# Will this change to a Trainium2 kernel pass its check?

The kernel runs 3 model parts in a row (pe, gru, lumina) on the 8 cores of one Trainium2 chip. It is written with Tile and Bass and kept as a source tree under src/, which a build step joins into one file. The check builds it, runs it in the instruction-level simulator with the race detector on, and compares the outputs with a reference. The source before the change passes.

## The change

~~~diff
--- /dev/null
+++ b/src/common/first.py
@@ -0,0 +1,19 @@
+from concourse import mybir
+from concourse.libnrt import get_dma_mask_from_physical, logical_to_physical_core_id
+from concourse.replica_groups import CoreAddress
+from src.common.exchange import ALL
+CORES, NODE = 8, 128
+def route(core):
+    rank = core % CORES
+    there = logical_to_physical_core_id(core - rank, 0)
+    return rank, CoreAddress.from_physical(there), get_dma_mask_from_physical(logical_to_physical_core_id(core, 0), there)
+def to_first(tc, sends, wholes, stream):
+    total = len(sends) * sum(bin(route(core)[2]).count("1") for core in range(CORES))
+    with tc.collective(replica_groups=ALL, shared_outs=wholes, sems=1, stream=stream) as cc:
+        for arm in tc.SwitchCoreId([mybir.EngineType.Pool], n=NODE):
+            rank, first, mask = route(arm.logical)
+            for place, source in sends:
+                cc.remote_dma(place(rank), source, remote_sem=cc.sems[0], pid=first.pnc, routing_id=first.rid, dma_engine_mask=mask)
+            if rank == 0:
+                cc.wait_inc(cc.sems[0], total, acquire=wholes)
+
--- a/src/gru/out.py
+++ b/src/gru/out.py
@@ -41,8 +41,10 @@
 def buffer(nc):
     return nc.dram_tensor("y1_all", [c.STEPS * 128, c.D], BF)
 def sends(t, buf):
-    out = [(buf[0:512, :], t["gyp"][:, :], "R (t i) f -> S (t R i) f", {"t": 4})]
+    rows = buf[:, :].rearrange("(t r i) f -> r t i f", t=c.STEPS, r=8)
+    out = [(lambda rank: rows[rank, 0:4], t["gyp"][:, :])]
     for g in range(2):
-        out.append((buf[512:768, c.OUT_W * g : c.OUT_W * g + c.OUT_W], t["gyl"][32 * g : 32 * g + 32, :], "R (t i) f -> S (t R i) f", {"t": 2}))
+        cols = slice(c.OUT_W * g, c.OUT_W * g + c.OUT_W)
+        out.append((lambda rank, cols=cols: rows[rank, 4:6, :, cols], t["gyl"][32 * g : 32 * g + 32, :]))
     return out
 
--- a/src/pe/out.py
+++ b/src/pe/out.py
@@ -3,9 +3,11 @@
 def buffers(nc):
     return nc.dram_tensor("y0_g", [c.ROWS - c.FIRST, c.D], BF), nc.dram_tensor("y0_e", [c.FIRST, c.D], BF)
 def sends_g(t, buf):
-    return [(buf[:, :], t["y_g"][:, :], "R (t i) f -> S (t R i) f", {"t": 6})]
+    place = lambda rank: buf[:, :].rearrange("(t r i) f -> r t i f", t=6, r=8)[rank]
+    return [(place, t["y_g"][:, :])]
 def sends_e(t, buf):
-    return [(buf[:, :], t["y_e"][:, :], "R (n m) f -> S (R m) (n f)", {"n": 2})]
+    place = lambda rank: buf[:, :].rearrange("(r m) (n f) -> r n m f", r=8, n=2)[rank]
+    return [(place, t["y_e"][:, :])]
 def store(nc, bufs, out, here):
     return (nc.sync.dma_start(out=out[c.FIRST :, :], in_=bufs[0][:, :], cond=here),
             nc.sync.dma_start(out=out[0 : c.FIRST, :], in_=bufs[1][:, :], cond=here))
--- a/src/schedule.py
+++ b/src/schedule.py
@@ -1,6 +1,7 @@
 from src.common import exchange, order
 from src.common.arena import BF, Arena
 from src.common.consts import Consts
+from src.common.first import to_first
 from src.common.stream import Stream
 from src.gru import out as gru_out
 from src.gru import section as gru_section
@@ -38,10 +39,10 @@
     every = mod.gather(tc, t)
     mlp_section.section(tc, a, t, k, ins, stream, tk, every)
     y0, y1 = pe_out.buffers(nc), gru_out.buffer(nc)
-    exchange.publish(tc, pe_out.sends_g(t, y0[0]), [y0[0][:, :]])
+    to_first(tc, pe_out.sends_g(t, y0[0]), [y0[0][:, :]], "y0")
     exchange.gather(tc, t["hn_all"][:, :, :, :], t["hn_own"][:, :, :], "R p q i -> S p R q i", hold=True,
                     body=lambda: gru_section.section(tc, a, t, k, ins, stream, tk, every))
-    exchange.publish(tc, pe_out.sends_e(t, y0[1]) + gru_out.sends(t, y1), [y0[1][:, :], y1[:, :]])
+    to_first(tc, pe_out.sends_e(t, y0[1]) + gru_out.sends(t, y1), [y0[1][:, :], y1[:, :]], "y1")
     sections.attend(tc, a, t, k, stream, tk)
     exchange.scatter(tc, [(t["lrecv"][:, :, :, :], t["lsend"][:, :, :, :])], "R p n S i -> S p n R i")
     sections.project(tc, a, t, k, stream, tk)
~~~

## Review

The change replaces exchange.publish by hand-written remote_dma collectives, each of which announces its arrivals on one semaphore in the arms of rank 0. The first question is how src/schedule.py orders the stages around both calls, which tiles the sends read, and where pe_out.store comes later.

~~~text
$ cat -n src/schedule.py | sed -n '1,70p'
1	from src.common import exchange, order
2	from src.common.arena import BF, Arena
3	from src.common.consts import Consts
4	from src.common.stream import Stream
5	from src.gru import out as gru_out
6	from src.gru import section as gru_section
7	from src.gru.plan import PLAN as GRU_PLAN
8	from src.lumina import mod, sections
9	from src.lumina import out as l_out
10	from src.lumina.plan import EARLY as LUMINA_EARLY
11	from src.lumina.plan import PLAN as LUMINA_PLAN
12	from src.pe import attention_true_max, back, front, load, mlp_section, qkv
13	from src.pe import out as pe_out
14	from src.pe.plan import PLAN as PE_PLAN
15	def run(tc, ins, outs):
16	    nc = tc.nc
17	    pid = nc.sync.partition_id()
18	    a = Arena(nc)
19	    k = Consts(tc, a)
20	    t = a.place(PE_PLAN)
21	    a.place(LUMINA_EARLY)
22	    a.place(GRU_PLAN)
23	    a.place(LUMINA_PLAN)
24	    load.own_rows(nc, t, ins, nc.scalar.partition_id())
25	    nc.vector.memset(t["ones"][:, :], 1.0)
26	    nc.vector.memset(t["V"][:, :, 64:128], 1.0)
27	    k.early(nc)
28	    qkv.frame(nc, t)
29	    stream = Stream(tc)
30	    def before_mix():
31	        tk = front.section(tc, a, t, k, ins, stream)
32	        tc.no_sync_barrier()
33	        attention_true_max.again(tc, a, t, k)
34	        k.late(nc)
35	        return tk
36	    tk = exchange.scatter(tc, [(t["recv_g"][:, :, :], t["send_g"][:, :, :]), (t["recv_e"][:, :, :], t["send_e"][:, :, :])], body=before_mix)
37	    back.section(tc, a, t, k, ins, stream, tk)
38	    every = mod.gather(tc, t)
39	    mlp_section.section(tc, a, t, k, ins, stream, tk, every)
40	    y0, y1 = pe_out.buffers(nc), gru_out.buffer(nc)
41	    exchange.publish(tc, pe_out.sends_g(t, y0[0]), [y0[0][:, :]])
42	    exchange.gather(tc, t["hn_all"][:, :, :, :], t["hn_own"][:, :, :], "R p q i -> S p R q i", hold=True,
43	                    body=lambda: gru_section.section(tc, a, t, k, ins, stream, tk, every))
44	    exchange.publish(tc, pe_out.sends_e(t, y0[1]) + gru_out.sends(t, y1), [y0[1][:, :], y1[:, :]])
45	    sections.attend(tc, a, t, k, stream, tk)
46	    exchange.scatter(tc, [(t["lrecv"][:, :, :, :], t["lsend"][:, :, :, :])], "R p n S i -> S p n R i")
47	    sections.project(tc, a, t, k, stream, tk)
48	    arrived = exchange.gather(tc, t["lh2_all"][:, :, :, :], t["lh2_own"][:, :, :], "R p q i -> S p R q i")
49	    for store in (*pe_out.store(nc, y0, outs[0], pid == 0), nc.sync.dma_start(out=outs[1][:, :], in_=y1[:, :], cond=pid == 0)):
50	        order.behind(tc, store, arrived, "output stores run beside lumina's MLP, not beside its exchanges")
51	    sections.feed_forward(tc, a, t, k, stream, tk)
52	    exchange.scatter(tc, [(t["lpr"][:, u, :], t[f"lps{u}"][:, :]) for u in range(2)], "R (S i) f -> S (R i) f")
53	    sections.finish(tc, a, t, k)
54	    l_out.send(tc, t)
55	    l_out.store(nc, t, outs[2])
~~~

Lines 41 and 44 publish y0 and y1, and lines 49-50 store them from rank 0's buffers behind arrived, which the gather of line 48 returns. How does exchange.publish order its sends, which barrier or stream does it use, and what is ALL?

~~~text
$ cat -n src/common/exchange.py | sed -n '1,80p'
1	ALL = [list(range(8))]
2	def nothing():
3	    return None
4	def scatter(tc, pairs, pattern="R p S f -> S p R f", body=nothing):
5	    with tc.collective(replica_groups=ALL, shared_outs=[r for r, _ in pairs], sems=len(pairs)) as cc:
6	        made = body()
7	        for (recv, send), sem in zip(pairs, cc.sems):
8	            n = cc.remote_dma_broadcast_einops(recv, send, remote_sem=sem, rearrange=pattern)
9	            cc.wait_inc(sem, n, acquire=[recv])
10	    return made
11	def gather(tc, recv, send, pattern="R p f -> S p R f", hold=False, body=nothing):
12	    with tc.collective(replica_groups=ALL, shared_outs=[recv], sems=1) as cc:
13	        body()
14	        n = cc.remote_dma_broadcast_einops(recv, send, remote_sem=cc.sems[0], repeat=pattern)
15	        return cc.wait_inc(cc.sems[0], n, acquire=[recv], block_collective=hold)
16	def publish(tc, sends, wholes, stream="outputs"):
17	    with tc.collective(replica_groups=ALL, shared_outs=wholes, sems=1, stream=stream) as cc:
18	        n = 0
19	        for recv, send, pattern, sizes in sends:
20	            n += cc.remote_dma_broadcast_einops(recv, send, remote_sem=cc.sems[0], repeat=pattern, sizes=sizes)
21	        cc.wait_inc(cc.sems[0], n, acquire=wholes)
~~~

Publish used remote_dma_broadcast_einops with the returned count n, awaited on each core, on stream "outputs" (lines 16-21); the new code splits that into streams "y0" and "y1" and announces its arrivals in the arms of rank 0 alone. Where are collective, remote_dma, wait_inc, SwitchCoreId and the mask and address helpers defined in the library?

~~~text
$ grep -rnE 'def (collective|remote_dma\w*|wait_inc|SwitchCoreId|get_dma_mask_from_physical|logical_to_physical_core_id|from_physical|_?switch_core\w*|remote_dma_broadcast_einops)\b|class (CoreAddress|Collective\w*|\w*Switch\w*)' lib/concourse
(library or docs, not printed)
~~~

The grep pointed to tile.py lines 727, 952, 1108, 2266 and 2623, and to libnrt.py lines 201 and 702. What does tile.py say of wait_inc and of its semaphore, acquire and block_collective, and of a wait placed under a core-id switch?

~~~text
$ cat -n lib/concourse/tile.py | sed -n '715,794p'
(library or docs, not printed)
~~~

What does collective in tile.py line 2266 promise about stream, sems, entry and exit barriers, and semaphore reuse between collectives?

~~~text
$ cat -n lib/concourse/tile.py | sed -n '2266,2345p'
(library or docs, not printed)
~~~

Tile.py lines 756-760 let the arms of a core-id switch declare unequal counts for one slot: what depends on it inside an arm goes by that arm's count, and what comes after the join by the greatest, to which the join lifts the rest; lines 2337-2341 say that slots come from the context's ring, and that every distinct stream costs a further set of barrier semaphores for the same groups (two sets with alternate_barrier_sems). What does remote_dma demand of addresses, mask, shapes and ready signals, and how much does one send increment the semaphore?

~~~text
$ cat -n lib/concourse/tile.py | sed -n '1100,1150p'
(library or docs, not printed)
~~~

Tile.py lines 1108-1139 show that remote_dma goes to gpsimd with the slot, and that the entry barrier wait comes from _entry_barrier_wait_once; the increment per send was not shown. How does that helper behave within switch arms, what does the join pad, and what does the slot ring do when a different stream takes the slot again?

~~~text
$ grep -rnE '_entry_barrier_wait_once|_waited_on_every_path|pads? the|other streams?|another stream|different streams?|increments? (of|per|by)|per engine|num_engines|bit_count|popcount' lib/concourse/tile.py
(library or docs, not printed)
~~~

The increment per send is still open. What does the stub bass_core_rust.pyi, which the earlier grep pointed to at line 242, say of gpsimd remote_dma: accepted shapes, increments per engine of the mask, and self sends?

~~~text
$ cat -n lib/concourse/bass_core_rust.pyi | sed -n '235,302p'
(library or docs, not printed)
~~~

The stub lines 242-254 gave only argument types; the grep pointed to tile.py line 646, which speaks of one increment per engine in a point-to-point send's masks, to 1416-1426 for the entry wait, and 2574. What are the class rules of that text on counts, ordering across streams, and slots of the ring?

~~~text
$ cat -n lib/concourse/tile.py | sed -n '620,699p'
(library or docs, not printed)
~~~

Tile.py lines 623-627 give a collective in another stream, for the same groups, barrier semaphores and a token of its own, and order it against the others only by a shared ring slot, a shared kept semaphore or the DMA queues both use; 643-648 count, for a local_sem= slot, as many increments for a point-to-point send as its masks taken together have engines. Open hazards: padded count on ranks 1-7, self-send mask, source shapes and reuse of y_g, y_e, gyp, gyl. Where in src/ do these tiles and any SwitchCoreId stand?

~~~text
$ grep -rnE 'SwitchCoreId|get_dma_mask|CoreAddress|\bcc?\.remote_dma\(|"(y_g|y_e|gyp|gyl)"|OUT_W\b.*=|STEPS\b.*= ?[0-9]|\b(FIRST|ROWS)\b.*= ?[0-9]|stream=|remote_dma_c|no_sync_barrier|TileContext\(' src
src/pe/config.py:1:ROWS, D, HEADS, HEAD, HIDDEN = 1280, 1024, 16, 64, 4096
src/pe/config.py:6:FIRST = 512
src/pe/config.py:8:STEPS, SEQ = 6, 16
src/pe/plan.py:65:    "y_g": ("D", 28672, (96, 1024), BF),
src/pe/plan.py:66:    "y_e": ("D", 30720, (128, 512), BF),
src/pe/mlp_section.py:43:        close(nc, a, s, done, "dve act pe", [(s.ge, ["hid", 0, 3]), (s.y, ["y_g"])], [every])
src/pe/out.py:6:    return [(buf[:, :], t["y_g"][:, :], "R (t i) f -> S (t R i) f", {"t": 6})]
src/pe/out.py:8:    return [(buf[:, :], t["y_e"][:, :], "R (n m) f -> S (R m) (n f)", {"n": 2})]
src/gru/drive.py:12:        last = nc.tensor.transpose(a.bank_bf(5, 96, at=96 * q), t["y_g"][:, 128 * q : 128 * q + 128], k.ident[0:96, 0:96])
src/gru/section.py:69:        ln.stats(nc, t, s, t["gyl"][:, :])
src/gru/config.py:1:D, STEPS, SEQ = 768, 6, 16
src/gru/config.py:5:OUT_W = 384
src/gru/plan.py:26:    "gyp": ("D", 61440, (64, 768), BF),
src/gru/plan.py:28:    "gyl": ("D", 14336, (128, 384), BF),
src/gru/load.py:28:    return [stream.load(nc.sync, t["gxl"][32 * g : 32 * g + 32, :], t["y_g"][64:96, c.OUT_W * (g % 2) : c.OUT_W * (g % 2) + c.OUT_W]) for g in range(4)]
src/gru/out.py:22:            last = nc.tensor.matmul(a.bank(6, c.OUT_W, rows=slice(32 * g, 32 * g + 32)), lhsT=t["glast"][:, q, :], rhs=t["gw_o"][:, q, at : at + c.OUT_W], start=q == 0, stop=q == c.K - 1, skip_group_check=True)
src/gru/out.py:29:    s.rs.up(pool.tensor_tensor(out=t["gyp"][:, :], in0=t["y_g"][0:64, 0:768], in1=t["gb_o"][:, :], op=ALU.add))
src/gru/out.py:36:        s.yp.up(nc.vector.tensor_tensor(out=t["gyp"][:, at : at + w], in0=a.bank(bank, w, rows=slice(0, 64)), in1=t["gyp"][:, at : at + w], op=ALU.add))
src/gru/out.py:40:    s.yl.up(nc.vector.tensor_tensor(out=t["gyl"][:, :], in0=a.bank(6, c.OUT_W), in1=t["gxl"][:, :], op=ALU.add))
src/gru/out.py:44:    out = [(buf[0:512, :], t["gyp"][:, :], "R (t i) f -> S (t R i) f", {"t": 4})]
src/gru/out.py:46:        out.append((buf[512:768, c.OUT_W * g : c.OUT_W * g + c.OUT_W], t["gyl"][32 * g : 32 * g + 32, :], "R (t i) f -> S (t R i) f", {"t": 2}))
src/schedule.py:32:        tc.no_sync_barrier()
src/common/exchange.py:16:def publish(tc, sends, wholes, stream="outputs"):
src/common/exchange.py:17:    with tc.collective(replica_groups=ALL, shared_outs=wholes, sems=1, stream=stream) as cc:
src/lumina/proj.py:27:    s.xm.up(v.tensor_tensor(out=t["lxm"][:, :], in0=t["gyl"][:, :], in1=t["lt32"][:, :], op=ALU.add))
src/lumina/config.py:2:ROWS, OWN, W = 256, 32, 384
src/lumina/ln.py:25:    s.hr.up(norm.normalize(nc, t["lh1"][:, :], t["gyl"][:, :], t["lmv"][:, 0:1], t["lmv"][:, 2:3]))
~~~

src/pe/plan.py 65-66 and src/gru/plan.py 26-28 give shapes that match the rank places element for element; the grep printed no SwitchCoreId in src/, so no precedent. libnrt.py line 702, printed by the first library grep, defines the mask: is it set for a self-send, and is its bit count fixed by the pair alone?

~~~text
$ cat -n lib/concourse/libnrt.py | sed -n '695,774p'
(library or docs, not printed)
~~~

libnrt.py 697-709 show the mask depends on two physical ids through rid and se_id; the helper _dma_mask_for, and so the self-send mask, was not shown. tile.py line 2623, printed by the first library grep, holds SwitchCoreId: which cores may n cover, what is arm.logical, and how do arms join when one announces a count and others do not?

~~~text
$ cat -n lib/concourse/tile.py | sed -n '2623,2700p'
(library or docs, not printed)
~~~

tile.py 2623-2660 answered the question: n of 128 repeats the same arms on every node, arm.logical is node 0's numbering, and at the join every semaphore lane, collective slots too, is raised to the highest count of any arm. Still open are the self-send mask, the shape rule of remote_dma and the depth of the slot ring. How does the changed kernel fare in the check?

## Verdict

1. The change sends y0 and y1 to rank 0 alone by remote_dma in core-id arms on Pool, with the wait in the arms of rank 0, instead of publish's broadcast and wait on each core (exchange.py 16-21). The streams become "y0" and "y1".
2. Count: for a local slot, tile.py 643-648 give a point-to-point send as many increments as its masks taken together have engines; the arrival slot likely gains the same. total is the sum of those bits over eight cores, times the number of sends. Ranks 1-7 receive nothing, but at the join each lane is raised to the highest count of any arm (2645-2648), so later waits there should be met. Closed, except for that increment rule and the self-send mask, whose helper was not read.
3. Order across streams: by 623-627, collectives of different streams on the same groups are ordered only through a ring slot or a kept semaphore that both take, or through DMA queues in common. The ring's depth was not read; this is open but likely safe.
4. Places: y_g is (96, 1024), y_e (128, 512), gyp (64, 768) and each gyl part 32 by 384 (plans 65-66, 26-28). The places hold 6x16, 2x64 by 512, 4x16 and 2x16 rows, equal in elements. Whether remote_dma takes unequal ranks is open; a refusal would come from there.
5. Stores: schedule.py 49-50 copy under pid == 0, and the wait acquires wholes.
6. The heaviest risk is the wait in the arms of rank 0 alone; the documented join covers it, so the kernel likely passes.

Forecast: passes.

## The check

~~~text
tile_stack_pe_gru_lumina.py: 47 modules, 2064 lines
Relative error of output 0 in the simulator: 3.132e-03
Relative error of output 1 in the simulator: 4.552e-03
Relative error of output 2 in the simulator: 4.995e-03
1 passed
~~~

## What the pass rests on

The run passed, so the arm-only wait with the padded join held, though the pass does not show why. The guard to test is that rank 0 alone announces the arrivals. What does the body of order.behind in src/common/order.py do with the stores?

~~~text
$ grep -rnE . src/common/order.py
1:from concourse import mybir
2:def behind(tc, later, earlier, reason):
3:    info = mybir.DependencyInfo(mybir.DependencyClass.Sync, mybir.DependencyReason.DATA)
4:    tc.add_manual_dep(later.ins, earlier.ins.name, info, reason=reason)
~~~

src/common/order.py lines 2-4 show that order.behind adds a manual sync dependency from each store on the gather's wait; the lines name no engine. schedule.py line 50 applies it to the three stores that nc.sync issues. What happens when each core's arm announces the same total though all sends go to rank 0?

The test if rank == 0 in to_first keeps the announced total in the arms of rank 0, the one core to which the sends go; tile.py 2645-2648 say the join then raises the slot's lane in the other arms to the largest total of any arm. With the announcement in each arm there is no difference to pad, so workers 2 to 8 should wait for arrivals that no core sends them, at the stores on nc.sync or at a ready signal that takes the slot, and the run should deadlock.

~~~diff
--- a/src/common/first.py
+++ b/src/common/first.py
@@ -14,6 +14,6 @@
             rank, first, mask = route(arm.logical)
             for place, source in sends:
                 cc.remote_dma(place(rank), source, remote_sem=cc.sems[0], pid=first.pnc, routing_id=first.rid, dma_engine_mask=mask)
-            if rank == 0:
+            if rank >= 0:
                 cc.wait_inc(cc.sems[0], total, acquire=wholes)
 
~~~

Deadlock of the run, not of the build: the message likely names a semaphore ("waiting for Sem...") on cores 1 to 7, at the y0 or y1 slot, with no race reported first.

~~~text
tile_stack_pe_gru_lumina.py: 47 modules, 2064 lines
E   concourse.bass_interp.DeadlockException: Deadlock detected!
Core 2 deadlocked waiting for Sem173 (collective_3_88), sem=0 is_ge 96 in I-7634
Core 2 deadlocked waiting for Sem97 (barrier_Pool_Activation_PE_DVE_SP_release), sem=0 is_ge 1 in I-6579
Core 2 deadlocked waiting for Sem97 (barrier_Pool_Activation_PE_DVE_SP_release), sem=0 is_ge 1 in I-6581
Core 2 deadlocked waiting for Sem96 (barrier_Pool_Activation_PE_DVE_SP_gather), sem=3 is_ge 4 in I-6585
Core 2 deadlocked waiting for Sem97 (barrier_Pool_Activation_PE_DVE_SP_release), sem=0 is_ge 1 in I-6577
(cores stuck: [0, 1, 2, 3, 4, 5, 6, 7]; every core's waits and its program are in check.log)
1 failed
~~~

## Why

In src/common/first.py, to_first addresses each send to rank 0, and the test rank == 0 keeps the announcement on cc.sems[0] in rank 0's arms; this version passed. With only that test changed to rank >= 0, each arm announced the total, though to_first sends nothing to ranks 1 to 7, and the run deadlocked: core 2 waited for Sem173 (collective_3_88), at 0, to reach 96; whether Sem173 served y0 or y1 is not printed. By SwitchCoreId in lib/concourse/tile.py, the join lifts each semaphore lane, collective slots included, to its highest count in any arm; the runs do not isolate this.

In these runs the kernel held where arrivals were announced only on cores to which the sends went, and hung where cores without such sends announced them too.

Read before the verdict: src/schedule.py:1-70, src/common/exchange.py:1-80, lib/concourse/tile.py:715-794, lib/concourse/tile.py:2266-2345, lib/concourse/tile.py:1100-1150, lib/concourse/bass_core_rust.pyi:235-302, lib/concourse/tile.py:620-699, lib/concourse/libnrt.py:695-774, lib/concourse/tile.py:2623-2700.
